# Will this change to a Trainium2 kernel pass its check?

The kernel runs 3 model parts in a row (falcon3, mt5d, qwen306) on the 8 cores of one Trainium2 chip. It is written with Tile and Bass and kept as a source tree under src/, which a build step joins into one file. The check builds it, runs it in the instruction-level simulator with the race detector on, and compares the outputs with a reference. The source before the change passes.

## The change

~~~diff
--- a/src/common/consts.py
+++ b/src/common/consts.py
@@ -30,8 +30,8 @@
         self.rows = take("rows", [R + 2, 256], BF16)
         self.cols = take("cols", [128, 4, R + 2], F32)
         self.table = k.nc.inline_tensor(per_core_table(), "t_core")
-        self.all = (self.gap, self.ident_f, self.ident, self.ones_f, self.ones, self.causal, self.turn, self.pair,
-                    self.key_at, self.eps, self.rows, self.cols)
+        self.first = (self.gap, self.ident_f, self.ident, self.ones_f, self.ones, self.causal, self.turn, self.pair, self.key_at, self.eps)
+        self.second = (self.ident_f, self.ident, self.ones_f, self.rows, self.cols)
         self.at, at = {}, 0
         for name, n in ROWS:
             self.at[name] = (at, at + n)
--- a/src/common/exchange.py
+++ b/src/common/exchange.py
@@ -21,6 +21,14 @@
         self.send(dst, src, block, repeat=pattern)
     def scatter(self, dst, src, pattern, block=False):
         self.send(dst, src, block, rearrange=pattern)
+    def to_pair(self, dst, slot, src):
+        sem = self.free.pop(0)
+        for arm in self.tc.SwitchCoreId([mybir.EngineType.Pool], n=ARMS):
+            rank = arm.logical % 8
+            for target in (rank, rank ^ 1):
+                to = core_of(arm, target)
+                self.cc.remote_dma(slot(rank % 2), src, remote_sem=sem, pid=to.pnc, routing_id=to.rid, dma_engine_mask=route(arm, rank, target))
+            self.cc.wait_inc(sem, sum(route(arm, r, rank).bit_count() for r in (rank, rank ^ 1)), acquire=[dst])
     def to_first(self, dst, slot, src):
         sem = self.free.pop(0)
         for arm in self.tc.SwitchCoreId([mybir.EngineType.Pool], n=ARMS):
--- a/src/common/shards.py
+++ b/src/common/shards.py
@@ -1,10 +1,9 @@
 ALL = ("core_a", "core_b", "hbm")
-KV = ("core_a", "core_b")
 QUARTER = ("core_b", "hbm")
 HALF = ("core_a",)
 def spec():
     falcon3 = {
-        "falcon3_w_q": (None, ALL), "falcon3_w_k": (None, KV), "falcon3_w_v": (None, KV),
+        "falcon3_w_q": (None, ALL), "falcon3_w_k": (None, ALL), "falcon3_w_v": (None, ALL),
         "falcon3_w_o": (None, ALL), "falcon3_g_m": (ALL,),
         "falcon3_w_gate": (None, ALL), "falcon3_w_up": (None, ALL), "falcon3_w_down": (ALL, None),
     }
--- a/src/falcon3/attention.py
+++ b/src/falcon3/attention.py
@@ -34,7 +34,7 @@
     o = k.bank[4 + t]
     for d in range(2):
         for j in range(t + 1):
-            mm = k.pe.matmul(o[:, 128 * d:128 * d + 128], p.v[:, j, d::2], p.pT[t][:, j, :], start=j == 0, stop=j == t)
+            mm = k.pe.matmul(o[:, 128 * d:128 * d + 128], p.v[:, j, 128 * d:128 * d + 128], p.pT[t][:, j, :], start=j == 0, stop=j == t)
     k.A.wait(k.P.up(mm))
     return k.A.up(k.act.copy(p.mix[t][:], o[:, 0:256]))
 def start(k):
@@ -47,7 +47,7 @@
     k.section.finish(mixed(k, 0, p.rows[0]), p.mix[0])
     k.section.uses("P", p.p[0], p.pT[0])
     k.section.finish(p.rows[1], p.p[1])
-    k.section.uses("VA", *k.bank[0:3], k.bank[4], k.bank[6], k.bank[7])
+    k.section.uses("VA", *k.bank[0:3], k.bank[4])
 def second(k):
     p = k.f
     k.section.finish(mixed(k, 1, p.rows[1]), p.mix[1])
--- a/src/falcon3/front.py
+++ b/src/falcon3/front.py
@@ -56,57 +56,69 @@
         for t in range(2):
             last = k.dve.tensor_tensor(out[:, t::2], b[:, 256 * i + 128 * t:256 * i + 128 * t + 128], p.rbc[:, t::2], ALU.mult)
     p.turn_ready = k.V.up(last)
-def project(k, name, bank, h):
+def project_q(k, h):
     p = k.f
-    w = getattr(p, "w" + name)
-    k.P.wait(p.w_in[name][h])
+    k.P.wait(p.w_in["q"][h])
     for j in range(8 * h, 8 * h + 8):
-        k.P.wait(p.xT_in[j // 4])
         for m in range(2):
-            mm = k.pe.matmul(k.bank[bank][:, 256 * m:256 * m + 256], w[:, j, 128 * m:128 * m + 128], p.xT[:, j, :],
+            mm = k.pe.matmul(k.bank[4][:, 256 * m:256 * m + 256], p.wq[:, j, 128 * m:128 * m + 128], p.xT[:, j, :],
                              start=j == 0 and m == 0, stop=j == 15, skip_group_check=True)
     return k.P.up(mm)
-def project_v(k, h):
+def halves(k):
     p = k.f
-    k.P.wait(p.w_in["v"][h])
-    for j in range(8 * h, 8 * h + 8):
+    for j in range(16):
+        k.P.wait(p.w_in["k"][j // 8], p.xT_in[j // 4])
+        mm = k.pe.matmul(k.bank[5][:, 0:256], p.wk[:, j, :], p.xT[:, j, :], start=j == 0, stop=j == 15)
+    k.V.wait(k.P.up(mm))
+    k.section.finish(k.V.up(k.dve.tensor_copy(p.k_half[:], k.bank[5][:, 0:256])), p.k_half, k.bank[5])
+    for j in range(16):
+        k.P.wait(p.w_in["v"][j // 8])
         for t in range(2):
-            mm = k.pe.matmul(k.bank[6][:, 256 * t:256 * t + 256], p.xT[:, j, 128 * t:128 * t + 128], p.wv[:, j, :],
+            mm = k.pe.matmul(k.bank[6][:, 128 * t:128 * t + 128], p.xT[:, j, 128 * t:128 * t + 128], p.wv[:, j, :],
                              start=j == 0 and t == 0, stop=j == 15, skip_group_check=True)
-    return k.P.up(mm)
-def turn(k, bank, out, full):
+    k.A.wait(k.P.up(mm))
+    k.section.finish(k.A.up(k.act.copy(p.v_half[:], k.bank[6][:, 0:256])), p.v_half, k.bank[6])
+def send_halves(k):
     p = k.f
-    b = k.bank[bank][:].rearrange("p (h n) -> p h n", h=2)
+    for name in "kv":
+        dst, src = getattr(p, name + "_pair"), getattr(p, name + "_half")
+        k.x.to_pair(dst[:], lambda i: dst[:, i, :], src[:])
+def turn(k, src, out, full):
+    p = k.f
     k.V.wait(full, p.turn_ready)
-    k.dve.tensor_tensor(p.t1[:], b, p.cos[:].unsqueeze(1).to_broadcast([128, 2, 256]), ALU.mult)
-    both = k.V.up(k.dve.tensor_tensor(p.t2[:], b, p.sin[:].unsqueeze(1).to_broadcast([128, 2, 256]), ALU.mult))
+    k.dve.tensor_tensor(p.t1[:], src, p.cos[:].unsqueeze(1).to_broadcast([128, 2, 256]), ALU.mult)
+    both = k.V.up(k.dve.tensor_tensor(p.t2[:], src, p.sin[:].unsqueeze(1).to_broadcast([128, 2, 256]), ALU.mult))
     k.V.wait(both)
     k.dve.tensor_tensor(out[:, 0, :], p.t1[:, 0, :], p.t2[:, 1, :], ALU.subtract)
     done = k.V.up(k.dve.tensor_tensor(out[:, 1, :], p.t1[:, 1, :], p.t2[:, 0, :], ALU.add))
     k.V.wait(done)
     return done
-def run(k, between):
-    p = k.f
+def first(k):
+    p, s = k.f, k.section
     warm(k, 7, 5)
     transpose_x(k)
     token_factors(k)
-    project(k, "q", 4, 0)
-    project(k, "k", 5, 0)
-    q = project(k, "q", 4, 1)
+    halves(k)
+    s.uses("P", p.x_rows, p.wk, p.wv, p.xT)
+    s.uses("VA", p.x_rows, p.small, p.junk, *k.bank[0:4], k.bank[7])
+def second(k):
+    p, s = k.f, k.section
+    project_q(k, 0)
     turn_tables(k)
-    k.c.turn_cols(k, k.bank[0], p.xT_in[0])
-    kk = project(k, "k", 5, 1)
-    p.q_in = turn(k, 4, p.q, q)
-    p.k_in = turn(k, 5, p.k, kk)
-    project_v(k, 0)
-    between(k)
-    k.A.wait(project_v(k, 1))
+    k.c.turn_cols(k, k.bank[0], None)
+    q = project_q(k, 1)
+    p.q_in = turn(k, k.bank[4][:].rearrange("p (h n) -> p h n", h=2), p.q, q)
+    s.uses("P", p.xT, p.wq, p.diag, p.cos_rows, p.sin_rows)
+    s.uses("VA", p.small, p.rbc, p.t1, p.t2, p.cos, p.sin, p.q, k.bank[2], k.bank[3], k.bank[4], k.bank[7])
+def third(k):
+    p, s = k.f, k.section
+    p.k_in = turn(k, p.k_pair[:], p.k, None)
+    v = p.v_pair[:].rearrange("p d (t n) -> p t d n", t=2)
     for t in range(2):
-        v = k.act.activation(p.v[:, t, :], k.bank[6][:, 256 * t:256 * t + 256], ACT.Copy, scale=p.small[:, t:t + 1])
-    p.v_in = k.A.up(v)
-    s = k.section
-    s.finish(p.k_in, k.bank[5])
-    s.finish(p.v_in, p.v)
-    s.uses("P", p.x_rows, p.xT, p.wq, p.wk, p.wv, p.diag, p.cos_rows, p.sin_rows, p.q, p.k)
-    s.uses("VA", p.x_rows, p.small, p.rbc, p.t1, p.t2, p.cos, p.sin, p.junk)
+        last = k.act.activation(p.v[:, t, :].rearrange("p (d n) -> p d n", d=2), v[:, t], ACT.Copy, scale=p.small[:, t:t + 1])
+    p.v_in = k.A.up(last)
+    s.finish(p.v_in, p.v, p.v_pair)
+    s.uses("V", p.k_pair, p.t1, p.t2, p.cos, p.sin)
+    s.uses("P", p.k, p.q)
+    s.uses("VA", p.small)
 
--- a/src/falcon3/load.py
+++ b/src/falcon3/load.py
@@ -9,12 +9,11 @@
 def qkv(k):
     p = k.f
     p.w_in = {"q": [], "k": [], "v": []}
-    for names in ("qk", "v"):
+    for n in "kvq":
         for h in range(2):
-            for n in names:
-                w = getattr(p, "w" + n)
-                src = k.ins["falcon3_w_" + n].rearrange("(p kt) n -> p kt n", kt=16)
-                p.w_in[n].append(k.w.load(w, w[:, 8 * h:8 * h + 8, :], src[:, 8 * h:8 * h + 8, :]))
+            w = getattr(p, "w" + n)
+            src = k.ins["falcon3_w_" + n].rearrange("(p kt) n -> p kt n", kt=16)
+            p.w_in[n].append(k.w.load(w, w[:, 8 * h:8 * h + 8, :], src[:, 8 * h:8 * h + 8, :]))
 def gain(k):
     p, b = k.f, k.batch[0]
     b.load(p.gain_raw, p.gain_raw[:], k.ins["falcon3_g_a"].rearrange("(p kt) -> p kt", p=128))
@@ -27,8 +26,9 @@
         b.load(dst, dst[:], k.ins[name].rearrange("(p t) d -> p t d", t=2))
 def wo(k):
     w = k.f.wo
+    src = k.ins["falcon3_w_o"].rearrange("(k p) n -> p k n", p=128)
     for h in range(2):
-        k.w.load(w, *paired(k, w[:, 8 * h:8 * h + 8, :], "falcon3_w_o", 4 * h, 4 * h + 4))
+        k.w.load(w, w[:, 8 * h:8 * h + 8, :], src[:, 8 * h:8 * h + 8, :])
 def gate_up(k, group, which="gate up"):
     p = k.f
     for n in which.split():
--- a/src/falcon3/plan.py
+++ b/src/falcon3/plan.py
@@ -8,7 +8,7 @@
         A = a.region("A")
         self.x_rows = A.take("f_x_rows", [128, 2, 2048], BF16, EARLY)
         self.xT = A.take("f_xT", [128, 16, 256], BF16, EARLY)
-        self.wq, self.wk, self.wv = (A.take(f"f_w{n}", [128, 16, 256], BF16, EARLY) for n in "qkv")
+        self.wq, self.wk, self.wv = (A.take(f"f_w{n}", [128, 16, 256 if n == "q" else 128], BF16, EARLY) for n in "qkv")
         self.wo = A.take("f_wo", [128, 16, 256], BF16, (F_FRONT, F_WO2))
         B = a.region("B0"), a.region("B1")
         self.gate, self.up = ([r.take(f"f_{n}{g}", [128, 4, 1024], BF16, (F_FRONT, F_FFN)) for g in range(4)] for r, n in zip(B, ("gate", "up")))
@@ -18,6 +18,11 @@
         self.x1_all = [E.take(f"f_x1_all{t}", [128, 8, 256], BF16, (F_WO, F_FFN2)) for t in range(2)]
         self.x1_own = E.take("f_x1_own", [128, 8, 64], BF16, (F_WO2, M_SELF))
         self.ssq_all = E.take("f_ssq_all", [8, 256], F32, (F_WO, F_FFN))
+        P = a.region("E", 16, 2)
+        self.k_pair = P.take("f_k_pair", [128, 2, 256], BF16, EARLY)
+        self.v_pair = P.take("f_v_pair", [128, 2, 256], BF16, EARLY)
+        P = a.region("S", 17, 1)
+        self.k_half, self.v_half = (P.take(f"f_{n}_half", [128, 256], BF16, EARLY) for n in "kv")
         E = a.region("E", 0)
         self.part_in = [E.take(f"f_part_in{i}", [128, 8, n], BF16, (F_DOWN, M_SELF)) for i, n in enumerate((192, 320))]
         E = a.region("E", 8)
--- a/src/schedule.py
+++ b/src/schedule.py
@@ -25,11 +25,20 @@
         load.wo(k)
         load.gate_up(k, 0)
         k.c.make_rest(k)
-        front.run(k, attention.start)
+        front.first(k)
+        k.section.uses("PVAG", *k.c.first)
+    front.send_halves(k)
+    with Section(k):
+        front.second(k)
+        k.section.uses("PVA", *k.c.second)
+    with Section(k):
+        front.third(k)
+        attention.start(k)
         front.own_x(k)
         warm(k, 7, 2)
         attention.first(k)
-        k.section.uses("PVAG", *k.c.all)
+        k.section.uses("P", p.x_rows, k.c.ident)
+        k.section.uses("V", k.c.causal)
     attention.send(k, 0)
     with Section(k):
         attention.second(k)
@@ -173,8 +182,8 @@
     m.norm = Columns(k, 6, 32, 768, m.sq, m.hg, m.r)
     q.norm = Columns(k, 8, 16, 1024, q.sq, q.hg, q.r)
     k.turner = cache.Turner(k)
-    into = (*f.mix_all, *f.x1_all, f.ssq_all, f.x1_own, *f.part_in, m.k_all, *m.v_all, m.ck_all, m.cv_all, m.h_all, m.part_in, m.next_in, q.sum1, q.sum2)
-    k.x = Exchange(k, 22, [t[:] for t in into] + [t[:, :] for t in (k.y0_all, k.y1_all, k.tail_all)])
+    into = (f.k_pair, f.v_pair, *f.mix_all, *f.x1_all, f.ssq_all, f.x1_own, *f.part_in, m.k_all, *m.v_all, m.ck_all, m.cv_all, m.h_all, m.part_in, m.next_in, q.sum1, q.sum2)
+    k.x = Exchange(k, 24, [t[:] for t in into] + [t[:, :] for t in (k.y0_all, k.y1_all, k.tail_all)])
     with tc.manual_schedule():
         falcon3(k)
         mt5d(k)
~~~

## Review

The diff splits the front of falcon3 into three sections and replaces k.c.all by first and second in src/common/consts.py. Which constants does each constant method write, and on which engine?

~~~text
$ cat -n src/common/consts.py | sed -n '1,80p'
1	import numpy as np
2	from src.common.arena import BF16, F32
3	from src.common.kernel import ALU, ds
4	from src.common.stages import END, F_FRONT
5	NEG = -1.0e30
6	LIFE = (F_FRONT, END)
7	EPS = 1.0e-6
8	ROWS = (("falcon3_g_m", 1), ("mt5d_g_a", 3), ("mt5d_g_c", 3), ("mt5d_g_m", 3), ("qwen306_g_a", 4), ("qwen306_g_m", 4))
9	R = 18
10	def per_core_table():
11	    t = np.zeros((8, 128, 2), np.float32)
12	    for c in range(8):
13	        t[c, :, 0] = 24 * c + np.arange(128) % 32
14	        t[c, :, 1] = float(c == 0)
15	    return t
16	class Consts:
17	    def __init__(self, k):
18	        region = k.arena.region("K")
19	        take = lambda name, shape, dtype: region.take("c_" + name, shape, dtype, LIFE)
20	        self.gap = take("gap", [128, 128], F32)
21	        self.ident_f, self.ident = take("ident_f", [128, 128], F32), take("ident", [128, 128], BF16)
22	        self.ones_f, self.ones = take("ones_f", [128, 128], F32), take("ones", [128, 128], BF16)
23	        self.causal = take("causal", [128, 256], F32)
24	        self.turn = take("turn", [128, 128], F32)
25	        self.pair = take("pair", [128, 16], F32)
26	        self.zero = take("zero", [128, 512], BF16)
27	        self.core = take("core", [128, 2], F32)
28	        self.key_at = take("key_at", [128, 192], F32)
29	        self.eps = take("eps", [128, 1], F32)
30	        self.rows = take("rows", [R + 2, 256], BF16)
31	        self.cols = take("cols", [128, 4, R + 2], F32)
32	        self.table = k.nc.inline_tensor(per_core_table(), "t_core")
33	        self.all = (self.gap, self.ident_f, self.ident, self.ones_f, self.ones, self.causal, self.turn, self.pair,
34	                    self.key_at, self.eps, self.rows, self.cols)
35	        self.at, at = {}, 0
36	        for name, n in ROWS:
37	            self.at[name] = (at, at + n)
38	            at += n
39	    def col(self, name):
40	        lo, hi = self.at[name]
41	        return self.cols[:, 0:2, lo:hi].rearrange("p m r -> p r m")
42	    def head(self, i, j):
43	        return self.cols[:, 2 + j, R + i:R + i + 1]
44	    def load(self, k):
45	        b, ins = k.batch[1], k.ins
46	        for name, n in ROWS:
47	            lo, hi = self.at[name]
48	            b.load(self.rows, self.rows[lo:hi, :], ins[name].rearrange("(r n) -> r n", r=n))
49	        for j, (gain, part) in enumerate((("qwen306_g_qn", "qwen306_cos"), ("qwen306_g_kn", "qwen306_sin"))):
50	            b.load(self.rows, self.rows[R:R + 1, 128 * j:128 * j + 128], ins[gain].rearrange("(r n) -> r n", r=1))
51	            for h in (0, 64):
52	                b.load(self.rows, self.rows[R + 1:R + 2, 128 * j + h:128 * j + h + 64], ins[part][:, :])
53	        self.rows_in = b.close()
54	    def load_core(self, k):
55	        b = k.batch[2]
56	        b.load(self.core, self.core[:], self.table[ds(k.pool.partition_id(), 1), :, :].rearrange("c p n -> (c p) n"))
57	        self.core_in = b.close()
58	    def make(self, k):
59	        line, g, v = k.G, k.pool, k.dve
60	        gap = line.up(g.iota(self.gap[:], [[1, 128]], base=0, channel_multiplier=-1, allow_small_or_imprecise_dtypes=True))
61	        k.V.wait(gap)
62	        v.tensor_scalar(self.ident[:], self.gap[:], 0.0, None, ALU.is_equal)
63	        self.ident_in = k.V.up(v.tensor_scalar(self.ident_f[:], self.gap[:], 0.0, None, ALU.is_equal))
64	        self.zero_in = line.up(g.memset(self.zero[:], 0.0))
65	        g.memset(self.ones_f[:], 1.0)
66	        g.memset(self.ones[:], 1.0)
67	        self.ones_in = line.up(g.memset(self.eps[:], EPS))
68	        g.memset(self.causal[:, 0:128], 0.0)
69	        self.iotas = line.up(g.iota(self.key_at[:], [[1, 192]], base=0, channel_multiplier=0, allow_small_or_imprecise_dtypes=True))
70	        for q in range(4):
71	            rows = self.pair[32 * q:32 * q + 32, :]
72	            k.G.wait(self.iotas)
73	            self.iotas = line.up(g.iota(rows, [[-2, 16]], base=8 * q, channel_multiplier=1, allow_small_or_imprecise_dtypes=True))
74	    def turn_cols(self, k, bank, free):
75	        k.P.wait(self.rows_in, self.ident_in, free)
76	        b, n = bank.bitcast(BF16), R + 2
77	        views = (self.rows[:, 0::2], self.rows[:, 1::2], self.rows[:, 0:128], self.rows[:, 128:256])
78	        for i, view in enumerate(views):
79	            full = k.pe.transpose(b[:, n * i:n * i + n], view, self.ident[0:n, 0:n])
80	        k.V.wait(k.P.up(full))
~~~

Lines 58 to 80 showed make and the head of turn_cols, which waits on rows_in and ident_in; lines past 80 were cut off. Which engines do make_rest and the rest of turn_cols use, and what do they read and write?

~~~text
$ cat -n src/common/consts.py | sed -n '80,120p'
80	        k.V.wait(k.P.up(full))
81	        self.cols_in = k.V.up(k.dve.tensor_copy(self.cols[:], b[:, 0:4 * n].rearrange("p (i n) -> p i n", i=4)))
82	        k.section.uses("V", bank)
83	    def make_rest(self, k):
84	        v = k.dve
85	        k.V.wait(self.iotas)
86	        v.tensor_scalar(self.causal[:, 128:256], self.gap[:], 0.0, NEG, ALU.is_gt, ALU.mult)
87	        minus = k.V.up(v.tensor_scalar(self.turn[:], self.gap[:], -64.0, -1.0, ALU.is_equal, ALU.mult))
88	        k.V.wait(minus)
89	        v.scalar_tensor_tensor(self.turn[:], self.gap[:], 64.0, self.turn[:], ALU.is_equal, ALU.add)
90	        square = k.V.up(v.tensor_scalar(self.pair[:], self.pair[:], -0.5, None, ALU.add))
91	        k.V.wait(square)
92	        square = k.V.up(v.tensor_tensor(self.pair[:], self.pair[:], self.pair[:], ALU.mult))
93	        k.V.wait(square)
94	        self.rest_in = k.V.up(v.tensor_scalar(self.pair[:], self.pair[:], 0.3, NEG, ALU.is_gt, ALU.mult))
~~~

The diff edits src/falcon3/front.py and its lines are the base for the new sections. Which tiles do the old functions wait on, and what do transpose_x and token_factors write and read?

~~~text
$ cat -n src/falcon3/front.py | sed -n '1,80p'
1	from src.common import norms
2	from src.common.arena import BF16
3	from src.common.kernel import ACT, ALU, ds
4	from src.common.warm import warm
5	from src.falcon3.config import DIM
6	def transpose_x(k):
7	    p, c = k.f, k.c
8	    p.xT_in, free = [], {}
9	    for i in range(8):
10	        t, q = i // 4, i % 4
11	        b = k.bank[q].bitcast(BF16)
12	        k.P.wait(p.x_in[t], c.ident_in, free.get(q))
13	        for m in range(4):
14	            full = k.pe.transpose(b[:, 128 * m:128 * m + 128], p.x_rows[:, t, 4 * q + m::16], c.ident[:])
15	        full = k.P.up(full)
16	        out = p.xT[:, 4 * q:4 * q + 4, 128 * t:128 * t + 128]
17	        if i % 2 == 0:
18	            k.V.wait(full, p.gain_in)
19	            gain = p.gain[:, 4 * q:4 * q + 4].unsqueeze(2).to_broadcast([128, 4, 128])
20	            free[q] = k.V.up(k.dve.tensor_tensor(out, b[:, 0:512].rearrange("p (m n) -> p m n", m=4), gain, ALU.mult))
21	        else:
22	            k.A.wait(full, p.gain_in)
23	            for m in range(4):
24	                last = k.act.activation(out[:, m, :], b[:, 128 * m:128 * m + 128], ACT.Copy, scale=p.gain[:, 4 * q + m:4 * q + m + 1])
25	            free[q] = k.A.up(last)
26	        if t:
27	            p.xT_in.append(free[q])
28	def own_x(k):
29	    p = k.f
30	    b = k.bank[3].bitcast(BF16)
31	    for m in range(2):
32	        for t in range(2):
33	            full = k.pe.transpose(b[:, 256 * m + 128 * t:256 * m + 128 * t + 128], p.x_rows[:, t, ds(k.rank * 256 + m, 128, 2)], k.c.ident[:])
34	    k.A.wait(k.P.up(full))
35	    p.own_done = k.A.up(k.act.copy(p.x_ownT[:], b[:, 0:512].rearrange("p (m n) -> p m n", m=2)))
36	    k.section.finish(p.own_done, p.x_ownT, k.bank[3])
37	def token_factors(k):
38	    p, ssq = k.f, None
39	    k.A.wait(k.c.ones_in)
40	    for t in range(2):
41	        k.A.wait(p.x_in[t], ssq)
42	        ssq = k.A.up(k.act.activation(p.junk[:], p.x_rows[:, t, :], ACT.Square, accum_out=p.small[:, t:t + 1]))
43	    p.factors_in = norms.rsqrt(k, p.small[:, 0:2], p.small[:, 0:2], DIM, ssq)
44	def turn_tables(k):
45	    p, c = k.f, k.c
46	    k.P.wait(c.ones_in, p.xT_in[2])
47	    for t, bank in enumerate((7, 2)):
48	        rows = norms.across(k, p.rbc[:, 128 * t:128 * t + 128], p.small[:, t:t + 1], p.diag, k.bank[bank], t, p.factors_in)
49	    b = k.bank[3].bitcast(BF16)
50	    k.P.wait(c.rows_in, p.xT_in[3])
51	    for i, src in enumerate((p.cos_rows, p.sin_rows)):
52	        for t in range(2):
53	            full = k.pe.transpose(b[:, 256 * i + 128 * t:256 * i + 128 * t + 128], src[:, t, :], c.ident[:])
54	    k.V.wait(k.P.up(full), rows)
55	    for i, out in enumerate((p.cos, p.sin)):
56	        for t in range(2):
57	            last = k.dve.tensor_tensor(out[:, t::2], b[:, 256 * i + 128 * t:256 * i + 128 * t + 128], p.rbc[:, t::2], ALU.mult)
58	    p.turn_ready = k.V.up(last)
59	def project(k, name, bank, h):
60	    p = k.f
61	    w = getattr(p, "w" + name)
62	    k.P.wait(p.w_in[name][h])
63	    for j in range(8 * h, 8 * h + 8):
64	        k.P.wait(p.xT_in[j // 4])
65	        for m in range(2):
66	            mm = k.pe.matmul(k.bank[bank][:, 256 * m:256 * m + 256], w[:, j, 128 * m:128 * m + 128], p.xT[:, j, :],
67	                             start=j == 0 and m == 0, stop=j == 15, skip_group_check=True)
68	    return k.P.up(mm)
69	def project_v(k, h):
70	    p = k.f
71	    k.P.wait(p.w_in["v"][h])
72	    for j in range(8 * h, 8 * h + 8):
73	        for t in range(2):
74	            mm = k.pe.matmul(k.bank[6][:, 256 * t:256 * t + 256], p.xT[:, j, 128 * t:128 * t + 128], p.wv[:, j, :],
75	                             start=j == 0 and t == 0, stop=j == 15, skip_group_check=True)
76	    return k.P.up(mm)
77	def turn(k, bank, out, full):
78	    p = k.f
79	    b = k.bank[bank][:].rearrange("p (h n) -> p h n", h=2)
80	    k.V.wait(full, p.turn_ready)
~~~

Lines 83 to 94 showed make_rest writing causal, turn and pair on the vector engine behind iotas; front.py 28 to 57 showed x_rows, ident, small and factors_in read in parts that the diff places in later sections. Where are Section, its uses and finish, and the counters defined?

~~~text
$ grep -rnE 'class |def (uses|finish|up|wait|load|close|across|rsqrt|region|take|core_of|route|warm)\b' src/common
src/common/warm.py:1:def warm(k, bank, count):
src/common/arena.py:11:class Arena:
src/common/arena.py:26:    def region(self, name, at=0.0, size=None):
src/common/arena.py:32:class Region:
src/common/arena.py:35:    def take(self, name, shape, dtype, live):
src/common/lines.py:1:class Counter:
src/common/lines.py:5:    def up(self, ins, by=1):
src/common/lines.py:9:class Line(Counter):
src/common/lines.py:13:    def wait(self, *marks):
src/common/lines.py:21:class Section:
src/common/lines.py:31:    def finish(self, mark, *tensors):
src/common/lines.py:34:    def uses(self, engines, *tensors):
src/common/stream.py:3:class Stream:
src/common/stream.py:8:    def load(self, tensor, dst, src):
src/common/stream.py:27:class Batch:
src/common/stream.py:30:    def load(self, tensor, dst, src):
src/common/stream.py:33:    def close(self):
src/common/consts.py:16:class Consts:
src/common/consts.py:44:    def load(self, k):
src/common/exchange.py:4:def core_of(arm, rank):
src/common/exchange.py:8:def route(arm, source, target):
src/common/exchange.py:10:class Exchange:
src/common/exchange.py:32:    def close(self):
src/common/norms.py:3:def rsqrt(k, out, total, dim, after):
src/common/norms.py:7:def across(k, out, col, diag, bank, t, after):
src/common/norms.py:15:class Columns:
src/common/kernel.py:10:class Kernel:
~~~

The grep placed the classes Counter and Line in src/common/lines.py at lines 1 and 9 and Section at 21. How do Section, uses and finish order the end of one section against the next, and do marks survive a section?

~~~text
$ cat -n src/common/lines.py | sed -n '1,70p'
1	class Counter:
2	    def __init__(self, k, name):
3	        self.sem, self.n, self.base = k.tc.alloc_semaphore(name), 0, 0
4	        k.counters.append(self)
5	    def up(self, ins, by=1):
6	        ins.then_inc(self.sem, by)
7	        self.n += by
8	        return self, self.n
9	class Line(Counter):
10	    def __init__(self, k, eng, name):
11	        super().__init__(k, name)
12	        self.eng, self.seen, self.name = eng, {}, name
13	    def wait(self, *marks):
14	        for m in marks:
15	            if m is None:
16	                continue
17	            who, n = m
18	            if n > who.base and n > self.seen.get(who, 0):
19	                self.eng.wait_ge(who.sem, n - who.base)
20	                self.seen[who] = n
21	class Section:
22	    def __init__(self, k):
23	        self.k, self.done, self.rest = k, {}, {}
24	    def __enter__(self):
25	        for c in self.k.counters:
26	            c.base = c.n
27	        self.body = self.k.tc.tile_critical(done=self.done)
28	        self.body.__enter__()
29	        self.k.section = self
30	        return self
31	    def finish(self, mark, *tensors):
32	        who, n = mark
33	        self.done.setdefault((who.sem, n - who.base), []).extend(t[:] for t in tensors)
34	    def uses(self, engines, *tensors):
35	        for t in tensors:
36	            self.rest.setdefault(id(t), (t, set()))[1].update(engines)
37	    def __exit__(self, *exc):
38	        if exc[0] is None:
39	            for c in self.k.counters:
40	                if c.n > c.base:
41	                    self.finish((c, c.n))
42	            for t, engines in self.rest.values():
43	                lines = [getattr(self.k, e) for e in engines]
44	                lines = [c for c in lines if c.n > c.base]
45	                assert lines, f"no engine of {engines} has a mark here: {t.name}"
46	                for c in lines:
47	                    self.finish((c, c.n), t)
48	        self.k.section = None
49	        return self.body.__exit__(*exc)
~~~

The diff starts sections from src/schedule.py and raises the Exchange count from 22 to 24; which loads and sections surround front.run in the old order?

~~~text
$ cat -n src/schedule.py | sed -n '1,76p'
1	from src.common.consts import Consts
2	from src.common.exchange import Exchange
3	from src.common.kernel import Kernel
4	from src.common.lines import Section
5	from src.common.norms import Columns
6	from src.common.warm import warm
7	from src.falcon3 import attention, down, ffn, front, load, plan, reduce, wo
8	from src.mt5d import attention as m_attention, cross, ffn as m_ffn, load as m_load, memory, out, plan as m_plan, qkv, reduce as m_reduce
9	from src.qwen306 import attention as q_attention, cache, ffn as q_ffn, load as q_load, plan as q_plan, qkv as q_qkv
10	LN_EXP, SILU, GELU = "natural_log_exp_and_others", "silu_and_others", "gelu_apprx_tanh_and_others"
11	def tables(k, name):
12	    k.act.preload_act_table_set(name)
13	def falcon3(k):
14	    p = k.f
15	    with Section(k):
16	        tables(k, LN_EXP)
17	        k.rank = k.pe.partition_id()
18	        load.x(k)
19	        k.c.make(k)
20	        load.gain(k)
21	        load.turn_rows(k)
22	        k.c.load(k)
23	        k.c.load_core(k)
24	        load.qkv(k)
25	        load.wo(k)
26	        load.gate_up(k, 0)
27	        k.c.make_rest(k)
28	        front.run(k, attention.start)
29	        front.own_x(k)
30	        warm(k, 7, 2)
31	        attention.first(k)
32	        k.section.uses("PVAG", *k.c.all)
33	    attention.send(k, 0)
34	    with Section(k):
35	        attention.second(k)
36	    attention.send(k, 1)
37	    with Section(k):
38	        warm(k, 4, 14)
39	    for t in range(2):
40	        with Section(k):
41	            if t == 0:
42	                k.w.hold_sent(p.mix[1])
43	                load.gate_up(k, 1, "gate")
44	            wo.run(k, t)
45	        wo.send(k, t)
46	    with Section(k):
47	        wo.squares(k)
48	        wo.residual(k)
49	        k.w.hold(warm(k, 4, 23))
50	        load.gate_up(k, 1, "up")
51	    wo.send_squares(k)
52	    wo.send_residual(k)
53	    with Section(k):
54	        ffn.start(k, 0)
55	    with Section(k):
56	        ffn.start(k, 1)
57	        k.w.depth = 6
58	        for group in (2, 3):
59	            load.gate_up(k, group)
60	        load.down(k)
61	        m_load.first(k, "kvq")
62	        m_load.memory(k)
63	        m_load.second(k)
64	        ffn.finish(k, lambda: tables(k, SILU))
65	        down.first(k)
66	        down.product(k, (4, 5))
67	    down.send(k, 0)
68	def mt5d(k):
69	    p = k.m
70	    with Section(k):
71	        down.product(k, range(6, 13))
72	        k.w.depth = 4
73	        k.w.hold(k.f.tile_in[9])
74	        m_load.third(k)
75	    with Section(k):
76	        tables(k, LN_EXP)
~~~

The diff adds to_pair beside to_first in src/common/exchange.py; how do send, to_first and close take semaphores, routes and waits, and does to_pair do so in the same way?

~~~text
$ cat -n src/common/exchange.py | sed -n '1,60p'
1	from concourse import mybir
2	from concourse.libnrt import ArmIdentity, get_dma_mask_from_physical
3	ARMS = 128
4	def core_of(arm, rank):
5	    first = int(arm) - int(arm) % 8
6	    chip = [ArmIdentity(first + q, n=ARMS) for q in range(8)]
7	    return next(a.pa for a in chip if a.logical % 8 == rank)
8	def route(arm, source, target):
9	    return get_dma_mask_from_physical(core_of(arm, source).phys, core_of(arm, target).phys)
10	class Exchange:
11	    def __init__(self, k, sems, shared):
12	        self.tc = k.tc
13	        self.block = k.tc.collective(replica_groups=[list(range(8))], sems=sems, shared_outs=shared)
14	        self.cc = self.block.__enter__()
15	        self.free = list(self.cc.sems)
16	    def send(self, dst, src, block, **pattern):
17	        sem = self.free.pop(0)
18	        inc = self.cc.remote_dma_broadcast_einops(dst, src, remote_sem=sem, **pattern)
19	        self.cc.wait_inc(sem, inc, acquire=[dst], block_collective=block)
20	    def gather(self, dst, src, pattern, block=False):
21	        self.send(dst, src, block, repeat=pattern)
22	    def scatter(self, dst, src, pattern, block=False):
23	        self.send(dst, src, block, rearrange=pattern)
24	    def to_first(self, dst, slot, src):
25	        sem = self.free.pop(0)
26	        for arm in self.tc.SwitchCoreId([mybir.EngineType.Pool], n=ARMS):
27	            rank, target = arm.logical % 8, core_of(arm, 0)
28	            self.cc.remote_dma(slot(rank), src, remote_sem=sem, pid=target.pnc, routing_id=target.rid,
29	                               dma_engine_mask=route(arm, rank, 0))
30	            if rank == 0:
31	                self.cc.wait_inc(sem, sum(route(arm, r, 0).bit_count() for r in range(8)), acquire=[dst])
32	    def close(self):
33	        self.block.__exit__(None, None, None)
~~~

The diff places k_pair and v_pair in region E at 16 and the halves in region S at 17; which tiles lie at those offsets and until which stage?

~~~text
$ cat -n src/falcon3/plan.py | sed -n '1,75p'
1	from src.common.arena import BF16, F32
2	from src.common.stages import F_ATT, F_DOWN, F_DOWN2, F_FFN, F_FFN2, F_FRONT, F_WO, F_WO2, M_QKV, M_SELF
3	EARLY = (F_FRONT, F_FRONT)
4	class Plan:
5	    def __init__(self, a):
6	        self.tile_in = {}
7	        self.ffn_in = {}
8	        A = a.region("A")
9	        self.x_rows = A.take("f_x_rows", [128, 2, 2048], BF16, EARLY)
10	        self.xT = A.take("f_xT", [128, 16, 256], BF16, EARLY)
11	        self.wq, self.wk, self.wv = (A.take(f"f_w{n}", [128, 16, 256], BF16, EARLY) for n in "qkv")
12	        self.wo = A.take("f_wo", [128, 16, 256], BF16, (F_FRONT, F_WO2))
13	        B = a.region("B0"), a.region("B1")
14	        self.gate, self.up = ([r.take(f"f_{n}{g}", [128, 4, 1024], BF16, (F_FRONT, F_FFN)) for g in range(4)] for r, n in zip(B, ("gate", "up")))
15	        self.down = a.region("C").take("f_down", [128, 8, 2048], BF16, (F_FRONT, M_QKV))
16	        E = a.region("E")
17	        self.mix_all = [E.take(f"f_mix_all{t}", [128, 8, 256], BF16, (F_ATT, F_WO2)) for t in range(2)]
18	        self.x1_all = [E.take(f"f_x1_all{t}", [128, 8, 256], BF16, (F_WO, F_FFN2)) for t in range(2)]
19	        self.x1_own = E.take("f_x1_own", [128, 8, 64], BF16, (F_WO2, M_SELF))
20	        self.ssq_all = E.take("f_ssq_all", [8, 256], F32, (F_WO, F_FFN))
21	        E = a.region("E", 0)
22	        self.part_in = [E.take(f"f_part_in{i}", [128, 8, n], BF16, (F_DOWN, M_SELF)) for i, n in enumerate((192, 320))]
23	        E = a.region("E", 8)
24	        self.part = [E.take(f"f_part{i}", [128, 8, n], BF16, (F_DOWN, M_SELF)) for i, n in enumerate((192, 320))]
25	        self.junk = a.region("E", 8).take("f_junk", [128, 2048], BF16, EARLY)
26	        S = a.region("S", 0, 8)
27	        self.q, self.k, self.v = (S.take(f"f_{n}", [128, 2, 256], BF16, (F_FRONT, F_ATT)) for n in "qkv")
28	        self.mix = [S.take(f"f_mix{t}", [128, 256], BF16, (F_ATT, F_WO2)) for t in range(2)]
29	        self.x_ownT = S.take("f_x_ownT", [128, 2, 256], BF16, (F_FRONT, F_WO2))
30	        self.rbc = S.take("f_rbc", [128, 256], F32, (F_FRONT, F_FFN2))
31	        self.small = S.take("f_small", [128, 16], F32, (F_FRONT, F_FFN))
32	        F = a.region("S", 8, 9)
33	        self.t1, self.t2 = (F.take(f"f_t{i}", [128, 2, 256], F32, EARLY) for i in (1, 2))
34	        self.cos, self.sin = (F.take(f"f_{n}", [128, 256], F32, EARLY) for n in ("cos", "sin"))
35	        self.cos_rows, self.sin_rows = (F.take(f"f_{n}_rows", [128, 2, 128], BF16, EARLY) for n in ("cos", "sin"))
36	        self.diag = F.take("f_diag", [128, 2, 128], F32, EARLY)
37	        self.gain, self.gain_raw = F.take("f_gain", [128, 16], F32, EARLY), F.take("f_gain_raw", [128, 16], BF16, EARLY)
38	        W = a.region("S", 8, 8)
39	        self.x1f = [W.take(f"f_x1f{t}", [128, 2, 128], F32, (F_WO, F_FFN)) for t in range(2)]
40	        self.x1g = [W.take(f"f_x1g{t}", [128, 256], BF16, (F_WO, F_FFN)) for t in range(2)]
41	        self.sq = [W.take(f"f_sq{t}", [128, 256], BF16, (F_WO, F_WO2)) for t in range(2)]
42	        self.x1b = W.take("f_x1b", [128, 8, 64], BF16, (F_WO, F_FFN))
43	        self.ssq = W.take("f_ssq", [1, 256], F32, (F_WO, F_FFN))
44	        self.diag2 = W.take("f_diag2", [128, 2, 128], F32, (F_WO, F_FFN))
45	        T = a.region("S", 17, 4)
46	        self.s = [T.take(f"f_s{t}", [128, 256], F32, (F_ATT, F_ATT)) for t in range(2)]
47	        self.p = [T.take(f"f_p{t}", [128, 256], BF16, (F_ATT, F_ATT)) for t in range(2)]
48	        self.pT = [T.take(f"f_pT{t}", [128, 2, 128], BF16, (F_ATT, F_ATT)) for t in range(2)]
49	        self.hid = a.region("S", 0).take("f_hid", [128, 8, 256], BF16, (F_FFN, M_QKV))
50	        self.act = [a.region("S", 4 + 3 * t).take(f"f_act{t}", [128, 256], F32, (F_FFN, F_FFN2)) for t in range(2)]
51	        self.glu = [a.region("S", 16 + 2 * t).take(f"f_glu{t}", [128, 2, 256], F32, (F_FFN, F_FFN2)) for t in range(2)]
52	        Y = a.region("S", 8, 5)
53	        self.y0T = Y.take("f_y0T", [128, 16, 32], BF16, (F_DOWN, M_SELF))
54	        self.y0r = Y.take("f_y0r", [32, 2048], BF16, (F_DOWN, M_SELF))
~~~

Lines.py 18 to 49 showed that inside a section a wait drops marks from before its base, and that the section hands done to tile_critical; plan.py puts s at S 17, where the halves lie. The hazards are halves overwritten during the send, the listing of batch tiles such as rows and of banks 6 and 7, and semaphore counts. How does the library treat done, unlisted tensors and the sources of remote transfers?

~~~text
$ grep -rnE 'tile_critical|done=|acquire=|release=|remote_dma\b|remote_dma\(|wait_inc' docs
(library or docs, not printed)
~~~

The grep pointed to docs/trainium-docs/programming-models/02-tile.md, lines 118 to 180 on sections, done and unlisted tensors, and line 87 on other cores' writes. What happens to a tile left out of done or only read?

~~~text
$ cat -n docs/trainium-docs/programming-models/02-tile.md | sed -n '135,184p'
(library or docs, not printed)
~~~

02-tile.md line 160 showed that drains stay, with a warning, when done= omits a tensor that the context writes, and that an access to an omitted tensor which the body writes is held until all earlier work is done; remote sources were not settled. No line printed so far waits for rest_in of consts.py 94. Which engines touch causal, ident, banks 6 and 7, s, k and v in src/falcon3/attention.py?

~~~text
$ cat -n src/falcon3/attention.py | sed -n '1,75p'
1	from src.common.arena import BF16
2	from src.common.kernel import ACT, ALU, X
3	from src.falcon3.config import SCALE
4	def scores(k, t):
5	    p, c = k.f, k.c
6	    n = 128 * (t + 1)
7	    b = k.bank[t]
8	    k.P.wait(p.q_in, p.k_in)
9	    for d in range(2):
10	        mm = k.pe.matmul(b[:, 0:n], p.q[:, d, 128 * t:128 * t + 128], p.k[:, d, 0:n], start=d == 0, stop=d == 1)
11	    m = p.small[:, 4 + 4 * t:5 + 4 * t]
12	    k.V.wait(k.P.up(mm))
13	    k.V.wait(k.V.up(k.dve.tensor_tensor(p.s[t][:, 0:n], b[:, 0:n], c.causal[:, 256 - n:256], ALU.add)))
14	    k.V.wait(k.V.up(k.dve.reduce_max(m, p.s[t][:, 0:n], X)))
15	    k.A.wait(k.V.up(k.dve.tensor_scalar(m, m, -SCALE, None, ALU.mult)))
16	    r = p.small[:, 5 + 4 * t:6 + 4 * t]
17	    return k.A.up(k.act.activation(p.p[t][:, 0:n], p.s[t][:, 0:n], ACT.Exp, bias=m, scale=SCALE, accum_out=r))
18	def weigh(k, t, exps):
19	    p = k.f
20	    n = 128 * (t + 1)
21	    r = p.small[:, 5 + 4 * t:6 + 4 * t]
22	    k.V.wait(exps)
23	    k.V.wait(k.V.up(k.dve.reciprocal(r, r)))
24	    return k.V.up(k.dve.tensor_scalar(p.p[t][:, 0:n], p.p[t][:, 0:n], r, None, ALU.mult))
25	def mixed(k, t, rows):
26	    p, c = k.f, k.c
27	    b = k.bank[2 + t].bitcast(BF16)
28	    k.P.wait(rows)
29	    for j in range(t + 1):
30	        full = k.pe.transpose(b[:, 128 * j:128 * j + 128], p.p[t][:, 128 * j:128 * j + 128], c.ident[:])
31	    k.V.wait(k.P.up(full))
32	    turned = k.V.up(k.dve.tensor_copy(p.pT[t][:, 0:t + 1, :], b[:, 0:128 * (t + 1)].rearrange("p (j n) -> p j n", n=128)))
33	    k.P.wait(turned, p.v_in)
34	    o = k.bank[4 + t]
35	    for d in range(2):
36	        for j in range(t + 1):
37	            mm = k.pe.matmul(o[:, 128 * d:128 * d + 128], p.v[:, j, d::2], p.pT[t][:, j, :], start=j == 0, stop=j == t)
38	    k.A.wait(k.P.up(mm))
39	    return k.A.up(k.act.copy(p.mix[t][:], o[:, 0:256]))
40	def start(k):
41	    p = k.f
42	    p.exps = [scores(k, t) for t in range(2)]
43	    k.section.uses("A", *p.s)
44	def first(k):
45	    p = k.f
46	    p.rows = [weigh(k, t, p.exps[t]) for t in range(2)]
47	    k.section.finish(mixed(k, 0, p.rows[0]), p.mix[0])
48	    k.section.uses("P", p.p[0], p.pT[0])
49	    k.section.finish(p.rows[1], p.p[1])
50	    k.section.uses("VA", *k.bank[0:3], k.bank[4], k.bank[6], k.bank[7])
51	def second(k):
52	    p = k.f
53	    k.section.finish(mixed(k, 1, p.rows[1]), p.mix[1])
54	    k.section.uses("P", p.p[1], p.pT[1], p.v, k.c.ident)
55	    k.section.uses("VA", k.bank[3], k.bank[5])
56	def send(k, t):
57	    k.x.gather(k.f.mix_all[t][:], k.f.mix[t][:], "R p f -> S p R f")
~~~

attention.py 10 to 39 showed V writing s, V reading causal, P reading ident and v, and banks 6 and 7 unused. s0 shares S 17 with both halves. Does the TileCollectiveContext in concourse/tile.py hold a later write until a send has read its source?

~~~text
$ grep -rnE 'local_sem|[Ss]ource|src.*(sent|send|read|overwrit)|overwrit.*(sent|send|src)|read.*of the send|wait_inc.*(send|src|arm)' lib/concourse/tile.py
(library or docs, not printed)
~~~

The grep named the lines on local_sem and on what releases a source, but did not show whether a wait_inc without local_sem proves the peer's copy was read. What does the check report for the changed kernel?

## Verdict

1. The change shards w_k and w_v over 8 cores, exchanges halves between rank and rank^1, and splits one section into three. Inside the old front section, marks ordered work across the engines; marks older than the base are now dropped (lines.py 18).
2. Constants: make_rest (consts.py 83-94) writes causal, turn and pair on the vector engine. The list first covers them at the final P, V, A and G marks, so attention.py 13 is ordered. Second lists rows, cols and ident. This point is closed.
3. Banks 6 and 7: attention.py computes nothing in them, and drains stay, with a warning, when done= omits a tensor that the context writes (02-tile.md 160). This point is closed.
4. Counts: each core waits for the routes from itself and its peer; two semaphores are added, 22 to 24. Slot rank % 2 matches the dimension order. The v and w_o layouts change together; wo.py was not read, so likely right.
5. Placement: k_pair and v_pair lie at E 16 to 18 with x1_own and ssq_all, which live later (plan.py 19-20).
6. Heaviest risk: k_half and v_half share S 17 with s0. For t=0 attention.py 13 writes 128 F32 columns, 512 bytes, which is k_half alone. This stays open and is weighed as likely ordered.
7. Stream loads and batch listings were not read: open, likely listed by their own load methods.

Forecast: passes.

## The check

~~~text
tile_stack_falcon3_mt5d_qwen306.py: 41 modules, 1787 lines
Relative error of output 0 in the simulator: 4.798e-03
Relative error of output 1 in the simulator: 7.653e-03
Relative error of output 2 in the simulator: 7.531e-03
1 passed
~~~

## What the pass rests on

The run passed with both halves counted, which did not show what guards them. The wait_inc count in to_pair, which sums the routes from rank and rank ^ 1, is the candidate. What does lib/concourse/tile.py do when a wait count is lower than the increments that arrive?

~~~text
$ grep -rnE 'def wait_inc|too (few|small|low)|all (of )?the increments|other increments|total.*increment|increments? .*(expect|count|left|more)|semaphore race|SemaphoreRace' lib/concourse/tile.py
(library or docs, not printed)
~~~

The grep pointed to lib/concourse/tile.py line 727 for wait_inc and 975 for the trigger; it did not answer the question on a low count. What does the docstring from 727 on say about the value?

~~~text
$ cat -n lib/concourse/tile.py | sed -n '727,800p'
(library or docs, not printed)
~~~

The docstring from line 727 showed that accesses which this core makes later to the acquire buffers are held until the announced arrivals are in, and that without block_collective, on a semaphore that is not a kept one, the marker itself executes nothing. Nothing there showed that a low count is refused. Does announcing only the rank's own increments, with both sends kept, break the run?

The count in wait_inc of to_pair sums the increments of the core's own send and of the peer's send, so the readers of k_pair and v_pair wait until both slots have arrived. With the own route alone in the sum, the same semaphore still receives increments from both senders, and the lower value can be met by any mixture of them. The turn and the scaled copy in front.third could then read a slot whose transfer is unfinished. The wait is ambiguous, so the race detector should refuse it.

~~~diff
--- a/src/common/exchange.py
+++ b/src/common/exchange.py
@@ -28,7 +28,7 @@
             for target in (rank, rank ^ 1):
                 to = core_of(arm, target)
                 self.cc.remote_dma(slot(rank % 2), src, remote_sem=sem, pid=to.pnc, routing_id=to.rid, dma_engine_mask=route(arm, rank, target))
-            self.cc.wait_inc(sem, sum(route(arm, r, rank).bit_count() for r in (rank, rank ^ 1)), acquire=[dst])
+            self.cc.wait_inc(sem, sum(route(arm, r, rank).bit_count() for r in (rank,)), acquire=[dst])
     def to_first(self, dst, slot, src):
         sem = self.free.pop(0)
         for arm in self.tc.SwitchCoreId([mybir.EngineType.Pool], n=ARMS):
~~~

The check should fail in the simulator, because increments of the own send and of the peer's send can both meet the lowered count.

~~~text
tile_stack_falcon3_mt5d_qwen306.py: 41 modules, 1787 lines
E   concourse.bass_interp.WorkerFailure: Worker process crashed during simulation: 2 (exit code 1), 3 (exit code 1), 6 (exit code 1), 7 (exit code 1)
E   Worker 2 raised RuntimeError: Attempt to read data for sbuf tensor timed_kernel/f_v_pair_130 (id: 43) accessed memory that's partially uninitialized [len(self.mem_ids) = 188]
E   caused by RuntimeError: in instruction I-1366: OpDebugInfo(OpDebugInfoData { op_name: None, tensorizer_id: None, filename: Some("tile_stack_falcon3_mt5d_qwen306.py"), lineno: Some(671), bass_funcname: Some("falcon3_front__third"), kernel_name: Some("test_tile_stack_falcon3_mt5d_qwen306:timed_kernel"), 
E   (The other workers' errors are in this exception's `raised`, and on stderr.)
1 failed
~~~

## Why

In src/common/exchange.py, to_pair announces the routes from rank and from rank ^ 1 on one semaphore and names the pair buffer in acquire. With both routes counted the kernel passed. With the own route alone counted, and both sends kept, worker 2 stopped in front.third on a read of f_v_pair that was partially uninitialized. The lowered count applied to both calls of to_pair, so the runs do not isolate the count for k_pair, and no run takes away the order between the k_half send and the later write of s0.

In these runs, the reads of the pair buffers filled by two senders held when the announced count covered both senders, and a read of v_pair failed when the count covered only the core's own send.

Read before the verdict: src/common/consts.py:1-80, src/common/consts.py:80-120, src/falcon3/front.py:1-80, src/common/lines.py:1-70, src/schedule.py:1-76, src/common/exchange.py:1-60, src/falcon3/plan.py:1-75, docs/trainium-docs/programming-models/02-tile.md:135-184, src/falcon3/attention.py:1-75.
